# Will this change to a Trainium2 kernel pass its check?

The kernel runs 3 model parts in a row (vitl, musicgen, llama1b) on the 8 cores of one Trainium2 chip. It is written with Tile and Bass and kept as a source tree under src/, which a build step joins into one file. The check builds it, runs it in the instruction-level simulator with the race detector on, and compares the outputs with a reference. The source before the change passes.

## The change

~~~diff
--- a/src/common/vectors.py
+++ b/src/common/vectors.py
@@ -10,10 +10,8 @@
             self.at[name] = slice(n, n + src.shape[1])
             n += src.shape[1]
     def load(self, engine):
-        with self.k.section(f"{self.layer}_vectors") as s:
-            for name, src in self.spec:
-                s.sp(engine.dma_start(out=self.raw[:, self.at[name]], in_=src, allow_slow_non_contiguous=True), 16)
-            s.rest(self.raw)
+        for name, src in self.spec:
+            engine.dma_start(out=self.raw[:, self.at[name]], in_=src, allow_slow_non_contiguous=True)
     def widen(self):
         with self.k.section(f"{self.layer}_widen") as s:
             s.dve(self.k.nc.vector.tensor_copy(out=self.wide[:], in_=self.raw[:]))
--- a/src/schedule.py
+++ b/src/schedule.py
@@ -40,67 +40,53 @@
 def stages(k, v, m, l, outs):
     first, second = k.half
     x, llama = k.x, l.loads()
-    products = [vitl_mlp.products(v), *mg_prepare.products(m)]
-    v.first.load(k.nc.scalar)
-    vitl_enter.load(k, v)
-    consts.build(k)
-    k.stream.pump(v.loads(), "vitl_load")
-    vitl_enter.load_own(k, v)
-    v.vec.load(k.nc.sync)
-    m.vec.load(k.nc.sync)
-    l.vec.load(k.nc.sync)
-    k.stream.pump(m.loads(), "mg_load")
-    k.stream.pump(llama[0:2], "llama_load0")
-    consts.preload(k, F.Exp)
-    vitl_enter.norm(k, v)
-    v.first.widen()
-    vitl_enter.flip(k, v)
-    vitl_enter.heads(k, v, 0)
-    vitl_enter.heads(k, v, 1)
+    enter(k, v, m, l, llama)
     vitl_attn.rows(k, v, 0)
     vitl_attn.mix(k, v, 0)
     x.scatter_half(first)
     vitl_attn.rows(k, v, 1)
-    fold.products(k, "fold", products)
+    fold.products(k, "vitl_fold", [vitl_mlp.products(v)])
+    v.vec.widen()
+    fold.biases(k, "vitl_fold_out", [vitl_mlp.products(v)])
     vitl_own.after_attention(k, v, 0)
     x.normed(first)
-    v.vec.widen()
-    m.vec.widen()
-    fold.biases(k, "fold_out", products)
     vitl_mlp.prepare(k, v)
     vitl_attn.mix(k, v, 1)
     x.scatter_half(second)
     consts.preload(k, F.Sigmoid)
+    fold.products(k, "mg_fold", mg_prepare.products(m))
     k.stream.pump(llama[2:4], "llama_load2", behind=[first.norm])
     vitl_mlp.up(k, v, 0)
     vitl_mlp.down(k, v, 0)
     x.scatter_half(first)
     vitl_own.after_attention(k, v, 1)
     x.normed(second)
-    mg_prepare.heads(k, m)
+    m.vec.widen()
+    fold.biases(k, "mg_fold_out", mg_prepare.products(m))
     vitl_own.result(k, v, 0)
     x.normed(first)
     x.result(first, first.rows, 6)
+    mg_prepare.heads(k, m)
     vitl_mlp.up(k, v, 1)
-    vitl_mlp.down(k, v, 1)
-    x.scatter_half(second)
     consts.preload(k, F.Exp)
     k.stream.pump(llama[4:6], "llama_load4", behind=[first.norm])
     mg_attn.rows(k, m, 0)
+    vitl_mlp.down(k, v, 1)
+    x.scatter_half(second)
     mg_attn.mix(k, m, 0)
     x.scatter_half(first)
     vitl_own.result(k, v, 1)
     x.normed(second)
     x.result(second, second.rows, 6)
-    mg_prepare.source(k, m)
     mg_own.after_attention(k, m, 0)
     x.normed(first)
+    mg_prepare.source(k, m)
     mg_prepare.later(k, m)
     mg_attn.rows(k, m, 1)
+    k.stream.pump(llama[6:9], "llama_load6", behind=[first.norm])
+    mg_cross.rows(k, m, 0)
     mg_attn.mix(k, m, 1)
     x.scatter_half(second)
-    k.stream.pump(llama[6:9], "llama_load6", behind=[first.norm])
-    mg_cross.rows(k, m, 0)
     mg_cross.mix(k, m, 0)
     x.scatter_half(first)
     mg_own.after_attention(k, m, 1)
@@ -109,12 +95,11 @@
     mg_own.after_cross(k, m, 0)
     x.normed(first)
     mg_cross.rows(k, m, 1)
-    mg_cross.mix(k, m, 1)
-    x.scatter_half(second)
-    consts.preload(k, F.Gelu_apprx_tanh)
     k.stream.pump(llama[9:12], "llama_load9", behind=[first.norm])
     store(k, outs[0], 1, second.rows)
     mg_mlp.up(k, m, 0)
+    mg_cross.mix(k, m, 1)
+    x.scatter_half(second)
     mg_mlp.down(k, m, 0)
     x.scatter_half(first)
     mg_own.after_cross(k, m, 1)
@@ -123,10 +108,10 @@
     mg_own.result(k, m, 0)
     x.result(first, first.rows1, 4)
     mg_mlp.up(k, m, 1)
+    consts.preload(k, F.Silu)
+    llama_rows.flip(k, l)
     mg_mlp.down(k, m, 1)
     x.scatter_half(second)
-    consts.preload(k, F.Silu)
-    llama_rows.flip(k, l)
     llama_rows.pick(k, l)
     store(k, outs[1], 0, first.rows1)
     llama_rows.scale(k, l)
@@ -142,4 +127,21 @@
         x.gather(6 + q, l.y[q][:], l.all[:, q, :])
     for q in (0, 1):
         k.nc.sync.dma_start(out=outs[2][:, 1024 * q : 1024 * q + 1024], in_=l.all[:, q, :])
+def enter(k, v, m, l, llama):
+    v.first.load(k.nc.scalar)
+    vitl_enter.load(k, v)
+    consts.build(k)
+    k.stream.pump(v.loads(), "vitl_load")
+    v.vec.load(k.nc.scalar)
+    k.stream.pump(m.loads(), "mg_load")
+    k.stream.pump(llama[0:2], "llama_load0")
+    consts.preload(k, F.Exp)
+    vitl_enter.norm(k, v)
+    vitl_enter.load_own(k, v)
+    m.vec.load(k.nc.gpsimd)
+    l.vec.load(k.nc.gpsimd)
+    v.first.widen()
+    vitl_enter.flip(k, v)
+    vitl_enter.heads(k, v, 0)
+    vitl_enter.heads(k, v, 1)
 
--- a/src/vitl/enter.py
+++ b/src/vitl/enter.py
@@ -9,10 +9,10 @@
         k.nc.sync.dma_start(out=p.x[c][:], in_=p.ins["x"][128 * c : 128 * c + 128, :])
 def load_own(k, p):
     nc = k.nc
-    pid = nc.sync.partition_id()
+    pid = nc.gpsimd.partition_id()
     for c in range(4):
         rows = p.ins["x"][96 * c : 96 * c + 96, :]
-        nc.sync.dma_start(out=p.xown[c // 2][12 * (c % 2) : 12 * (c % 2) + 12, :], in_=rows[k.ds(pid * 12, 12), :])
+        nc.gpsimd.dma_start(out=p.xown[c // 2][12 * (c % 2) : 12 * (c % 2) + 12, :], in_=rows[k.ds(pid * 12, 12), :])
 def norm(k, p):
     nc = k.nc
     with k.section("vitl_norm") as s:
~~~

## Review

The diff removes the section around the vector loads in src/common/vectors.py and reorders src/schedule.py widely. In the main hunk, how does the unchanged schedule order folds, heads, ups, downs and mixes, and what does it import?

~~~text
$ cat -n src/schedule.py | sed -n '1,80p'
1	import concourse.bass as bass
2	from concourse import mybir
3	from src.common import consts, fold
4	from src.common.core import Core
5	from src.common.exchange import Exchange
6	from src.common.ops import F
7	from src.common.stream import Stream
8	from src.common.work import Attn, Half
9	from src.llama1b import down as llama_down
10	from src.llama1b import gate as llama_gate
11	from src.llama1b import rows as llama_rows
12	from src.llama1b.plan import Plan as LlamaPlan
13	from src.musicgen import attn as mg_attn
14	from src.musicgen import cross as mg_cross
15	from src.musicgen import mlp as mg_mlp
16	from src.musicgen import own as mg_own
17	from src.musicgen import prepare as mg_prepare
18	from src.musicgen.plan import Plan as MgPlan
19	from src.vitl import attn as vitl_attn
20	from src.vitl import enter as vitl_enter
21	from src.vitl import mlp as vitl_mlp
22	from src.vitl import own as vitl_own
23	from src.vitl.plan import Plan as VitlPlan
24	E = mybir.EngineType
25	def store(k, out, h, rows):
26	    for t in (0, 1):
27	        at = 96 * (2 * h + t)
28	        k.nc.sync.dma_start(out=out[at : at + 96, :], in_=rows[:, t, :])
29	def run(tc, ins, outs):
30	    k = Core(tc, ins, outs)
31	    k.ds = bass.ds
32	    k.stream = Stream(k)
33	    k.half = [Half(k, h) for h in (0, 1)]
34	    k.attn = Attn(k)
35	    v, m, l = VitlPlan(k), MgPlan(k), LlamaPlan(k)
36	    k.x = Exchange(k, [t for w in k.half for t in (*w.recv, w.norm, w.rows, w.rows1)])
37	    with tc.manual_schedule(engines={E.Activation, E.DVE, E.Pool, E.SP}):
38	        stages(k, v, m, l, outs)
39	    k.x.close()
40	def stages(k, v, m, l, outs):
41	    first, second = k.half
42	    x, llama = k.x, l.loads()
43	    products = [vitl_mlp.products(v), *mg_prepare.products(m)]
44	    v.first.load(k.nc.scalar)
45	    vitl_enter.load(k, v)
46	    consts.build(k)
47	    k.stream.pump(v.loads(), "vitl_load")
48	    vitl_enter.load_own(k, v)
49	    v.vec.load(k.nc.sync)
50	    m.vec.load(k.nc.sync)
51	    l.vec.load(k.nc.sync)
52	    k.stream.pump(m.loads(), "mg_load")
53	    k.stream.pump(llama[0:2], "llama_load0")
54	    consts.preload(k, F.Exp)
55	    vitl_enter.norm(k, v)
56	    v.first.widen()
57	    vitl_enter.flip(k, v)
58	    vitl_enter.heads(k, v, 0)
59	    vitl_enter.heads(k, v, 1)
60	    vitl_attn.rows(k, v, 0)
61	    vitl_attn.mix(k, v, 0)
62	    x.scatter_half(first)
63	    vitl_attn.rows(k, v, 1)
64	    fold.products(k, "fold", products)
65	    vitl_own.after_attention(k, v, 0)
66	    x.normed(first)
67	    v.vec.widen()
68	    m.vec.widen()
69	    fold.biases(k, "fold_out", products)
70	    vitl_mlp.prepare(k, v)
71	    vitl_attn.mix(k, v, 1)
72	    x.scatter_half(second)
73	    consts.preload(k, F.Sigmoid)
74	    k.stream.pump(llama[2:4], "llama_load2", behind=[first.norm])
75	    vitl_mlp.up(k, v, 0)
76	    vitl_mlp.down(k, v, 0)
77	    x.scatter_half(first)
78	    vitl_own.after_attention(k, v, 1)
79	    x.normed(second)
80	    mg_prepare.heads(k, m)
~~~

Lines 43, 64 and 69 of src/schedule.py show one shared products list and a single fold, and lines 1 to 23 give the imports. The diff splits that fold into two pairs of calls. Which PSUM bank does src/common/fold.py give to products and biases?

~~~text
$ cat -n src/common/fold.py | sed -n '1,60p'
1	from src.common.ops import A, group
2	def products(k, name, parts):
3	    nc, bank = k.nc, k.banks[k.FOLD_BANK]
4	    with k.section(name) as s:
5	        col = 0
6	        for weights, vec, bias, out, more in parts:
7	            for w in weights:
8	                for m in range(w.shape[2] // 128):
9	                    group(k, s, bank[:, col : col + 1], [(w[:, j, 128 * m : 128 * m + 128], vec.bf16(bias)[:, j : j + 1]) for j in range(8)])
10	                    col += 1
11	            s.rest(*weights, vec.raw)
12	        s.rest(bank)
13	def biases(k, name, parts):
14	    nc, bank, col = k.nc, k.banks[k.FOLD_BANK], 0
15	    with k.section(name) as s:
16	        for weights, vec, bias, out, more in parts:
17	            src = bank[:, col : col + out.shape[1]]
18	            col += out.shape[1]
19	            if more is None:
20	                s.dve(nc.vector.tensor_copy(out=out[:], in_=src))
21	            else:
22	                s.dve(nc.vector.tensor_tensor(out=out[:], in0=src, in1=vec[more], op=A.add))
23	                s.rest(vec.wide)
24	            s.ends(s.dve, out)
25	        s.rest(bank)
26	def scale(k, name, weights, vec, gain):
27	    with k.section(name) as s:
28	        for w in weights:
29	            for j in range(8):
30	                s.dve(k.nc.vector.tensor_scalar(out=w[:, j, :], in0=w[:, j, :], scalar1=vec[gain][:, j : j + 1], scalar2=None, op0=A.mult))
31	            s.ends(s.dve, w)
32	        s.rest(vec.wide)
~~~

Lines 3 to 12 and 14 to 18 of src/common/fold.py show both calls on k.banks[k.FOLD_BANK] from column 0. The sums of the new mg_fold have to stay in that bank until mg_fold_out, across vitl_mlp.up, vitl_mlp.down and vitl_own.after_attention. Which lines of src/ take a PSUM bank, and which numbers do they use?

~~~text
$ grep -rnE 'banks|_BANK|bank\(|BANK' src
src/vitl/mlp.py:28:                    src = k.banks.of(w.h, m // 2, 1)[:, 192 * (i % 2) : 192 * (i % 2) + 192]
src/vitl/mlp.py:32:        s.rest(w.norm, w.hT, p.up, p.bgate, p.bup, *p.gate, k.consts.ident, *k.banks.half(h))
src/vitl/mlp.py:37:        s.rest(w.hidT, p.down, *k.banks.half(h))
src/vitl/attn.py:7:        s.rest(w.qT, *(k.half[i].kT for i in (0, 1)), *k.attn.rows(), *k.banks.half(h))
src/vitl/attn.py:12:        s.rest(*k.attn.probs, *k.attn.flipT, *(k.half[i].v for i in (0, 1)), w.mixT, p.wo, p.first.wide, k.consts.ident, *k.banks.half(h))
src/vitl/enter.py:1:from src.common.banks import b16
src/vitl/enter.py:35:            lo, hi = (b16(k.banks[2 * c + i]) for i in (0, 1))
src/vitl/enter.py:47:        s.rest(*p.n, p.hT, p.first.wide, k.consts.ident, *k.banks.t[0:6])
src/vitl/enter.py:54:        s.rest(w.qT, w.kT, w.v, p.hT, p.wq, p.wk, p.wv, p.first.wide, k.banks.of(h, 0, 1), k.banks.of(h, 1, 1))
src/musicgen/cross.py:15:        s.rest(w.norm, w.hT, w.qT, p.cq, p.cbias, p.kT, *k.attn.rows(), k.consts.ident, *k.banks.half(h))
src/musicgen/cross.py:20:        s.rest(*k.attn.probs, *k.attn.flipT, p.v, w.mixT, p.co, p.zero, k.consts.ident, *k.banks.half(h))
src/musicgen/mlp.py:15:        s.rest(w.norm, w.hT, p.up, p.ubias, k.consts.ident, *k.banks.half(h))
src/musicgen/mlp.py:20:        s.rest(w.hidT, p.down, *k.banks.half(h))
src/musicgen/attn.py:14:        s.rest(w.norm, w.hT, w.qT, w.kT, w.v, p.wq, p.wk, p.wv, p.bias, k.consts.ident, *k.banks.half(h))
src/musicgen/attn.py:18:        s.rest(w.qT, w.kT, *([k.half[0].kT] if h else []), *k.attn.rows(), k.consts.ident, k.consts.mask, *k.banks.half(h))
src/musicgen/attn.py:23:        s.rest(*k.attn.probs, *k.attn.flipT, *(k.half[i].v for i in range(h + 1)), w.mixT, p.wo, p.bias, k.consts.ident, *k.banks.half(h))
src/musicgen/prepare.py:1:from src.common.banks import b16
src/musicgen/prepare.py:5:    nc, bank = k.nc, k.banks[k.FOLD_BANK]
src/common/flip.py:1:from src.common.banks import b16
src/common/flip.py:6:        bank = b16(k.banks.of(w.h, t, 0))
src/common/mix.py:1:from src.common.banks import b16
src/common/mix.py:10:        bank, vs = k.banks.of(w.h, t, 1), values(t)
src/common/mix.py:24:    bank, n = b16(k.banks.of(w.h, t, 0)), vs[0][1]
src/common/mix.py:37:    left, right = k.banks.of(w.h, t, 0), k.banks.of(w.h, t, 1)
src/common/owner.py:6:    banks = [k.banks.of(w.h, 0, i)[0:OWN, :] for i in (0, 1)]
src/common/owner.py:7:    for bank, cols in zip(banks, LR):
src/common/owner.py:11:        for bank, cols in zip(banks, LR):
src/common/owner.py:15:    return banks
src/common/owner.py:16:def top_part(k, s, w, banks, done):
src/common/owner.py:20:        a = s.act(nc.scalar.activation(out=w.top[:, LR[i]], in_=banks[i], func=F.Copy))
src/common/owner.py:23:def own_norm(k, s, w, banks, eps, low):
src/common/owner.py:26:    stat = s.dve(nc.vector.bn_stats(out=m.raw[0:OWN, 0, :], in_=banks[0]))
src/common/owner.py:28:    top = top_part(k, s, w, banks, lambda i: (pe.sem, pe.n) if i else (dve.sem, stat))
src/common/owner.py:30:    s.dve(nc.vector.bn_stats(out=m.raw[0:OWN, 1, :], in_=banks[1]))
src/common/owner.py:34:    n = s.dve(nc.vector.tensor_scalar(out=w.yn[:, LEFT], in0=banks[0], scalar1=m.mv[0:OWN, 0:1], scalar2=m.rs[0:OWN, 0:1], op0=A.subtract, op1=A.mult))
src/common/owner.py:36:    a = s.act(nc.scalar.activation(out=w.yn[:, RIGHT], in_=banks[1], func=F.Identity, bias=m.rs[0:OWN, 1:2], scale=m.rs[0:OWN, 0:1]))
src/common/owner.py:40:        s.dve(nc.vector.tensor_tensor(out=w.low[:, LEFT], in0=banks[0], in1=w.top[:, LEFT], op=A.subtract))
src/common/owner.py:42:        s.dve(nc.vector.tensor_tensor(out=w.low[:, RIGHT], in0=banks[1], in1=w.top[:, RIGHT], op=A.subtract))
src/common/owner.py:45:        banks = sum_rows(k, s, w, residual)
src/common/owner.py:48:            top_part(k, s, w, banks, lambda i: (pe.sem, n))
(65 lines in all)
~~~

The result printed the banks taken in vitl, musicgen and part of common: most through k.banks.half(h) or k.banks.of, src/musicgen/prepare.py line 5 through k.FOLD_BANK as the fold does; no definition of half or of is among the printed lines. They are sought in src/common/banks.py: which bank numbers do half and of return?

~~~text
$ cat -n src/common/banks.py | sed -n '1,40p'
1	from src.common.ops import BF16, F32
2	class Banks:
3	    def __init__(self, nc):
4	        self.t = [nc.alloc_psum_tensor(f"bank{i}", [128, 512], F32) for i in range(8)]
5	    def of(self, half, tile, i):
6	        return self.t[4 * half + 2 * tile + i]
7	    def half(self, half):
8	        return self.t[4 * half : 4 * half + 4]
9	    def __getitem__(self, i):
10	        return self.t[i]
11	def b16(bank):
12	    return bank[:].bitcast(BF16)
~~~

The number behind the name used at src/common/fold.py line 3 is needed: which lines of src/ set or use FOLD_BANK?

~~~text
$ grep -rnE FOLD_BANK src
src/musicgen/prepare.py:5:    nc, bank = k.nc, k.banks[k.FOLD_BANK]
src/common/core.py:33:    FOLD_BANK = 3
src/common/fold.py:3:    nc, bank = k.nc, k.banks[k.FOLD_BANK]
src/common/fold.py:14:    nc, bank, col = k.nc, k.banks[k.FOLD_BANK], 0
~~~

FOLD_BANK is 3 at src/common/core.py line 33, and src/common/banks.py lines 6 and 8 put bank 3 inside half(0), as of(0, 1, 1). In the diff vitl_mlp.up and vitl_mlp.down for half 0 stand between mg_fold and mg_fold_out. Do they write columns of bank 3, and through which shared helper?

~~~text
$ cat -n src/vitl/mlp.py | sed -n '1,45p'
1	from src.common.flip import flip_half
2	from src.common import fold
3	from src.common.mlp import down_half, up_half
4	from src.common.ops import A, F
5	from src.vitl.config import GATE
6	def products(p):
7	    return [p.up], p.vec, "b_m", p.bup, "bup"
8	def prepare(k, p):
9	    with k.section("vitl_gate_bias") as s:
10	        s.dve(k.nc.vector.tensor_scalar(out=p.bgate[:], in0=p.bup[:], scalar1=GATE, scalar2=None, op0=A.mult))
11	        s.rest(p.bup, p.bgate)
12	    fold.scale(k, "vitl_scale", [p.up], p.vec, "g_m")
13	def up(k, p, h):
14	    w, nc, freed = k.half[h], k.nc, {}
15	    with k.section(f"vitl_up{h}") as s:
16	        d, a = flip_half(k, s, w)
17	        nc.tensor.wait_ge(s.dve.sem, d)
18	        nc.tensor.wait_ge(s.act.sem, a)
19	        def act(s, w, m, bank):
20	            gate = p.gate[m % 2]
21	            nc.scalar.wait_ge(s.pe.sem, s.pe.n)
22	            if m >= 2:
23	                nc.scalar.wait_ge(s.dve.sem, freed[m - 2])
24	            n = s.act(nc.scalar.activation(out=gate[:], in_=bank, func=F.Sigmoid, bias=p.bgate[:, m : m + 1], scale=GATE))
25	            if m % 2:
26	                nc.vector.wait_ge(s.act.sem, n)
27	                for i in (m - 1, m):
28	                    src = k.banks.of(w.h, m // 2, 1)[:, 192 * (i % 2) : 192 * (i % 2) + 192]
29	                    freed[i] = s.dve(nc.vector.scalar_tensor_tensor(out=w.hidT[:, i, :], in0=src, scalar=p.bup[:, i : i + 1], in1=p.gate[i % 2][:], op0=A.add, op1=A.mult))
30	        up_half(k, s, w, p.up, act)
31	        s.ends(s.dve, w.hidT)
32	        s.rest(w.norm, w.hT, p.up, p.bgate, p.bup, *p.gate, k.consts.ident, *k.banks.half(h))
33	def down(k, p, h):
34	    w = k.half[h]
35	    with k.section(f"vitl_down{h}") as s:
36	        down_half(k, s, w, p.down)
37	        s.rest(w.hidT, p.down, *k.banks.half(h))
~~~

Line 4 of src/common/fold.py opens a section and line 12 rests bank; src/vitl/mlp.py line 37 rests k.banks.half(h). The common half of the mlp path likely stands in src/common/mlp.py. Which tiles and columns does it write for half 0?

~~~text
$ cat -n src/common/mlp.py | sed -n '1,50p'
1	from src.common.mix import send_tile
2	from src.common.ops import group, tile
3	def up_half(k, s, w, weight, act):
4	    for pair in (0, 1):
5	        bank = k.banks.of(w.h, pair, 1)
6	        for i in (0, 1):
7	            m = 2 * pair + i
8	            group(k, s, bank[:, 192 * i : 192 * i + 192], [(weight[:, j, 128 * m : 128 * m + 128], w.hT[:, j, :]) for j in range(8)])
9	        for i in (0, 1):
10	            act(s, w, 2 * pair + i, bank[:, 192 * i : 192 * i + 192])
11	def down_half(k, s, w, weight):
12	    for t in (0, 1):
13	        send_tile(k, s, w, t, [(w.hidT[:, m, tile(t)], weight[:, m, :]) for m in range(4)])
~~~

src/musicgen/prepare.py line 5 also takes k.FOLD_BANK, and the diff calls its products for the fold and moves heads and source. How many columns does mg_fold fill, which bias tiles does mg_fold_out write, and who else uses the bank there?

~~~text
$ cat -n src/musicgen/prepare.py | sed -n '1,60p'
1	from src.common.banks import b16
2	from src.common import fold
3	from src.common.ops import F, group
4	def source(k, p):
5	    nc, bank = k.nc, k.banks[k.FOLD_BANK]
6	    with k.section("mg_source") as s:
7	        b = b16(bank)
8	        for j in range(6):
9	            n = s.pe(nc.tensor.transpose(b[:, 128 * j : 128 * j + 128], p.mem[:, j::6], k.consts.ident[:]))
10	        nc.scalar.wait_ge(s.pe.sem, n)
11	        n = s.act(nc.scalar.activation(out=p.memT[:].rearrange("p j t -> p (j t)"), in_=b[:, 0:768], func=F.Copy))
12	        nc.tensor.wait_ge(s.act.sem, n)
13	        group(k, s, bank[:, 0:128], [(p.ck[:, j, :], p.memT[:, j, :]) for j in range(6)])
14	        n = group(k, s, bank[:, 128:256], [(p.memT[:, j, :], p.cv[:, j, :]) for j in range(6)])
15	        nc.vector.wait_ge(s.pe.sem, n)
16	        s.dve(nc.vector.tensor_copy(out=p.kT[:], in_=bank[:, 0:128]))
17	        s.dve(nc.vector.tensor_copy(out=p.v[:], in_=bank[:, 128:256]))
18	        s.dve(nc.vector.memset(p.zero[:], 0.0))
19	        s.rest(p.mem, p.memT, p.ck, p.cv, p.kT, p.v, p.zero, k.consts.ident, bank)
20	def products(p):
21	    return [([p.wq, p.wk, p.wv], p.vec, "b_a", p.bias, None), ([p.cq], p.vec, "b_c", p.cbias, None), ([p.up], p.vec, "b_m", p.ubias, None)]
22	def heads(k, p):
23	    fold.scale(k, "mg_scale_a", [p.wq, p.wk, p.wv], p.vec, "g_a")
24	def later(k, p):
25	    fold.scale(k, "mg_scale_c", [p.cq], p.vec, "g_c")
26	    fold.scale(k, "mg_scale_m", [p.up], p.vec, "g_m")
~~~

Line 5 of src/common/mlp.py with pair 1 and half 0 gives bank 4*0+2*1+1 = 3, and line 8 writes columns 0 to 383 of it before mg_fold_out. The scratch k.attn of src/schedule.py line 34 is used by mg_cross.rows before mg_attn.mix in the diff: does src/common/work.py keep one copy of probs for both halves?

~~~text
$ cat -n src/common/work.py | sed -n '1,50p'
1	from src.common.norm import Moments
2	from src.common.ops import BF16, F32, HALF, OWN, TILE
3	class Half:
4	    def __init__(self, k, h):
5	        place, self.h = k.arena.place, h
6	        tiles = lambda region, name: [place(region, f"{name}{2 * h + t}", [TILE, 1024], BF16, at=(2 * h + t) * 2048) for t in (0, 1)]
7	        self.send, self.recv = tiles("send", "send"), tiles("recv", "recv")
8	        self.rows = place("vitl_rows", f"vitl_rows{h}", [TILE, 2, 1024], BF16)
9	        self.rows1 = place("mg_rows", f"mg_rows{h}", [TILE, 2, 1024], BF16)
10	        self.norm = place("norm", f"norm{h}", [TILE, 2, 1024], BF16)
11	        self.hT = place("hT", f"hT{h}", [128, 8, HALF], BF16)
12	        self.qT = place("heads", f"qT{h}", [128, HALF], BF16)
13	        self.kT = place("heads", f"kT{h}", [128, HALF], BF16)
14	        self.v = place("heads", f"v{h}", [TILE, 2, 128], BF16)
15	        self.mixT = place("heads", f"mixT{h}", [128, HALF], BF16)
16	        self.hidT = place("hid", f"hidT{h}", [128, 4, HALF], BF16)
17	        self.yn = place("send", f"yn{h}", [OWN, 1024], BF16, at=4096 * h)
18	        self.top = place("own", f"top{h}", [OWN, 1024], BF16)
19	        self.low = place("own", f"low{h}", [OWN, 1024], BF16)
20	        self.moments = Moments(k, "const", f"m{h}")
21	class Attn:
22	    def __init__(self, k):
23	        place = k.arena.place
24	        self.probs = [place("probs", f"probs{t}", [TILE, 2, 384], BF16) for t in (0, 1)]
25	        self.flipT = [place("flipT", f"flipT{t}", [128, 768], BF16) for t in (0, 1)]
26	        self.peak, self.total, self.inv = ([place("const", f"{n}{t}", [TILE, 2], F32) for t in (0, 1)] for n in ("peak", "total", "inv"))
27	    def rows(self):
28	        return *self.probs, *self.peak, *self.total, *self.inv
~~~

src/vitl/mlp.py lines 15 and 32 open a section and rest the banks, but nothing read so far says what that orders. src/common/core.py holds FOLD_BANK and likely section. Does a section order accesses to one tile from different sections, so that an overwrite of bank 3 is ordered rather than racing?

~~~text
$ cat -n src/common/core.py | sed -n '1,70p'
1	from concourse import mybir
2	from src.common.arena import Arena
3	from src.common.banks import Banks
4	ENGINES = ("pe", "act", "dve", "pool", "sp")
5	SETS = 8
6	class Count:
7	    def __init__(self, sem):
8	        self.sem, self.n = sem, 0
9	    def __call__(self, ins, by=1):
10	        ins.then_inc(self.sem, by)
11	        self.n += by
12	        return self.n
13	class Section:
14	    def __init__(self, core, name):
15	        self.core, self.name, self.done, self.others = core, name, {}, []
16	        turn = core.turn % SETS
17	        core.turn += 1
18	        self.pe, self.act, self.dve, self.pool, self.sp = (Count(s) for s in core.sets[turn])
19	    def __enter__(self):
20	        self.guard = self.core.tc.tile_critical(name=self.name, done=self.done)
21	        self.guard.__enter__()
22	        return self
23	    def ends(self, count, *tensors):
24	        self.done.setdefault((count.sem, count.n), []).extend(t[:] for t in tensors)
25	    def rest(self, *tensors):
26	        self.others += [t[:] for t in tensors]
27	    def __exit__(self, *exc):
28	        for count in (self.pe, self.act, self.dve, self.pool, self.sp):
29	            if count.n:
30	                self.done.setdefault((count.sem, count.n), []).extend(self.others)
31	        return self.guard.__exit__(*exc)
32	class Core:
33	    FOLD_BANK = 3
34	    def __init__(self, tc, ins, outs):
35	        self.tc, self.nc, self.ins, self.outs = tc, tc.nc, ins, outs
36	        self.arena, self.banks = Arena(tc.nc), Banks(tc.nc)
37	        self.sets = [[tc.alloc_semaphore(f"s{i}_{e}") for e in ENGINES] for i in range(SETS)]
38	        self.turn = 0
39	    def section(self, name):
40	        return Section(self, name)
41	    def tensors_of(self, *views, but=()):
42	        found = {v.tensor.name: v.tensor for v in (x[:] for x in views)}
43	        for t in but:
44	            found.pop(t[:].tensor.name, None)
45	        return list(found.values())
~~~

Sections rest through tile_critical (src/common/core.py lines 20 and 30), and src/common/work.py line 24 indexes probs by tile, not half. The diff also moves pumps ahead of vitl_mlp.down(1), mg_attn.mix(1) and mg_cross.mix(1). Where do the plans put the weights?

~~~text
$ grep -rnE 'place\(.*"(w|up|down|gate|ring|stream|slot|co|cq)|def loads|loads|REGION|"(hid|probs|norm|vitl_rows)":|place\(f?"[a-z_]*(weight|w[0-9]|slot|llama|ring)|def place|raw = |wide = ' src
src/vitl/plan.py:8:        self.wq, self.wk, self.wv = (a.place(f"vitl_{n}", f"vitl_{n}", [128, 8, 128], BF16) for n in ("wq", "wk", "wv"))
src/vitl/plan.py:23:        self.bup = a.place("const", "vitl_up_bias", [128, 4], F32)
src/vitl/plan.py:24:        self.bgate = a.place("const", "vitl_gate_bias", [128, 4], F32)
src/vitl/plan.py:25:    def loads(self):
src/musicgen/plan.py:7:        self.wq, self.wk, self.wv, self.cq = (a.place(f"mg_{n}", f"mg_{n}", [128, 8, 128], BF16) for n in ("wq", "wk", "wv", "cq"))
src/musicgen/plan.py:9:        self.wo, self.co = (a.place(f"mg_{n}", f"mg_{n}", [128, 1024], BF16) for n in ("wo", "co"))
src/musicgen/plan.py:16:        self.bias = a.place("const", "mg_bias", [128, 3], F32)
src/musicgen/plan.py:17:        self.cbias = a.place("const", "mg_cbias", [128, 1], F32)
src/musicgen/plan.py:18:        self.ubias = a.place("const", "mg_ubias", [128, 4], F32)
src/musicgen/plan.py:19:        self.zero = a.place("const", "mg_zero", [128, 1], F32)
src/musicgen/plan.py:22:    def loads(self):
src/schedule.py:42:    x, llama = k.x, l.loads()
src/schedule.py:47:    k.stream.pump(v.loads(), "vitl_load")
src/schedule.py:52:    k.stream.pump(m.loads(), "mg_load")
src/common/norm.py:4:        self.raw = k.arena.place(region, f"{name}_raw", [128, 2, 6], F32)
src/common/arena.py:14:    "norm": 4 * 2 * KB,
src/common/arena.py:18:    "probs": 2 * 1536,
src/common/arena.py:20:    "hid": 2 * 1536,
src/common/arena.py:42:    def place(self, region, name, shape, dtype, at=None):
src/common/work.py:26:        self.peak, self.total, self.inv = ([place("const", f"{n}{t}", [TILE, 2], F32) for t in (0, 1)] for n in ("peak", "total", "inv"))
src/common/stream.py:7:    def pump(self, loads, name, depth=RING, behind=()):
src/common/stream.py:15:            for i, (tensor, dst, src) in enumerate(piece for load in loads for piece in pieces(*load)):
src/common/consts.py:5:        place = lambda name, shape, dtype=BF16: k.arena.place("const", name, shape, dtype)
src/common/vectors.py:6:        self.raw = k.arena.place("const", f"{layer}_raw", [128, width], BF16)
src/common/vectors.py:7:        self.wide = k.arena.place("const", f"{layer}_wide", [128, width], F32)
src/build.py:181:    def place(name):
src/llama1b/plan.py:8:        pieces = lambda n, shape: [a.place(f"llama_{n}", f"llama_{n}{i}", shape, BF16, at=8192 * i) for i in range(4)]
src/llama1b/plan.py:10:        hid = lambda name, shape, dtype=BF16: a.place("llama_hid", f"l_{name}", shape, dtype)
src/llama1b/plan.py:17:        self.scale = a.place("const", "l_scale", [ROWS, 4], F32)
src/llama1b/plan.py:28:    def loads(self):
~~~

The printed place lines name vitl_wq, mg_wq and llama_ regions with different strings; region offsets stay unread, so shared bytes are not excluded. Another open point is the pump of src/common/stream.py line 7, which the diff moves relative to down and mix. On which engine and semaphore does it run, and what does behind order?

~~~text
$ cat -n src/common/stream.py | sed -n '1,50p'
1	RING = 12
2	PIECE = 1024
3	class Stream:
4	    def __init__(self, core):
5	        self.core, self.next = core, 0
6	        self.ring = [core.tc.alloc_semaphore(f"load{i}") for i in range(RING)]
7	    def pump(self, loads, name, depth=RING, behind=()):
8	        nc, tc = self.core.nc, self.core.tc
9	        sems = [self.ring[(self.next + i) % RING] for i in range(depth)]
10	        self.next += depth
11	        done, raised = {}, dict.fromkeys(sems, 0)
12	        with tc.tile_critical(name=name, done=done):
13	            if behind:
14	                nc.sync.keepalive_nop([nc.sync.lower_ap(t[:]) for t in behind])
15	            for i, (tensor, dst, src) in enumerate(piece for load in loads for piece in pieces(*load)):
16	                sem = sems[i % depth]
17	                if raised[sem]:
18	                    nc.sync.wait_ge(sem, raised[sem])
19	                raised[sem] += 16
20	                nc.sync.dma_start(out=dst, in_=src).then_inc(sem, 16)
21	                done[(sem, raised[sem])] = [tensor[:], *(t[:] for t in behind)]
22	def pieces(tensor, src):
23	    shape = tensor.shape
24	    cols = min(PIECE, shape[-1])
25	    if len(shape) == 2:
26	        for at in range(0, shape[1], cols):
27	            yield tensor, tensor[:, at : at + cols], src[:, at : at + cols]
28	        return
29	    rows = PIECE // cols
30	    for j in range(0, shape[1], rows):
31	        end = min(j + rows, shape[1])
32	        for at in range(0, shape[2], cols):
33	            yield tensor, tensor[:, j:end, at : at + cols], src[:, j:end, at : at + cols]
~~~

src/common/stream.py lines 12 to 21 show nc.sync as the issuing queue, waits per ring semaphore, and keepalive_nop on the behind tiles; what that lowers to was not read. Region offsets, the bodies of the rows and mix functions and the exchange code also stay unread. Do the outputs differ from the reference because mg_fold's sums and the probs are overwritten before use?

## Verdict

1. The change splits the fold and puts vitl_mlp.up and down of half 0 between mg_fold and mg_fold_out. 2. Before, schedule.py lines 64 to 69 kept products and biases together, with only after_attention, normed and widens between; FOLD_BANK was not rested by half 0's MLP in that span. 3. FOLD_BANK is 3 (core.py line 33). mg_fold fills eight columns if q, k, v and cq give one each (plan.py line 7) and up gives four (ubias, plan.py line 18), starting at column 0 (fold.py lines 5 to 10). 4. For half 0 and pair 1, mlp.py line 5 takes bank 4*0+2*1+1 = 3, and line 8 writes columns 0 to 383. The sums are lost; mg_fold_out (fold.py lines 17 to 22) copies foreign values into bias, cbias and ubias. 5. Both sections rest the same bank (fold.py lines 12 and 25, vitl/mlp.py line 32), so the accesses are likely ordered: no race, and the bank is written memory of the same tensor. 6. A second loss: probs is indexed by tile (work.py line 24), and mg_cross.rows(0) rests it between mg_attn.rows(1) and mg_attn.mix(1); likely mix reads cross probabilities. The same would hold for mg_cross.rows(1) only if rows followed before its mix, which they do not. 7. Open: vector loads outside a section, queue moves to gpsimd, exchange order, and region offsets for moved llama pumps. They weigh less than step 4.

Forecast: wrong values.

## The check

~~~text
tile_stack_vitl_musicgen_llama1b.py: 37 modules, 1124 lines
Relative error of output 0 in the simulator: 3.859e-03
Relative error of output 1 in the simulator: 8.256e-01
Relative error of output 2 in the simulator: 7.805e-01
E   AssertionError: relative error 8.255711e-01 > 2e-2 in output 1
E   assert 0.8255710884049942 < 0.02
1 failed
~~~

## Finding the cause

The run printed relative error 8.256e-01 in output 1 and 3.859e-03 in output 0, so the vitl output holds and the musicgen one does not. Step 6 of the verdict took mix for a reader of probs without lines. Which lines of src/ write or read probs, flipT, total and inv?

~~~text
$ grep -rnE 'probs|\.inv|\.total|flipT' src
src/vitl/attn.py:12:        s.rest(*k.attn.probs, *k.attn.flipT, *(k.half[i].v for i in (0, 1)), w.mixT, p.wo, p.first.wide, k.consts.ident, *k.banks.half(h))
src/vitl/plan.py:18:        self.gate = [a.place("flipT", f"vitl_gate{t}", [128, 192], F32, at=1536 * t) for t in (0, 1)]
src/musicgen/cross.py:20:        s.rest(*k.attn.probs, *k.attn.flipT, p.v, w.mixT, p.co, p.zero, k.consts.ident, *k.banks.half(h))
src/musicgen/attn.py:23:        s.rest(*k.attn.probs, *k.attn.flipT, *(k.half[i].v for i in range(h + 1)), w.mixT, p.wo, p.bias, k.consts.ident, *k.banks.half(h))
src/common/mix.py:15:                ins = nc.tensor.matmul(bank[r, 0:TILE], lhsT=v[0:n, r], rhs=b.flipT[t][0:n, col : col + TILE], start=i == 0, stop=i == len(vs) - 1)
src/common/mix.py:28:            ins = nc.tensor.transpose(bank[0:n, col : col + TILE], b.probs[t][:, head, n * i : n * i + n], k.consts.ident[0:TILE, 0:TILE])
src/common/mix.py:32:        return s.act.sem, s.act(nc.scalar.activation(out=b.flipT[t][0:n, 0:cols], in_=bank[0:n, 0:cols], func=F.Copy))
src/common/mix.py:34:    return s.dve.sem, s.dve(nc.vector.tensor_copy(out=b.flipT[t][0:n, 0:cols], in_=bank[0:n, 0:cols]))
src/common/arena.py:18:    "probs": 2 * 1536,
src/common/arena.py:19:    "flipT": 2 * 1536,
src/common/work.py:24:        self.probs = [place("probs", f"probs{t}", [TILE, 2, 384], BF16) for t in (0, 1)]
src/common/work.py:25:        self.flipT = [place("flipT", f"flipT{t}", [128, 768], BF16) for t in (0, 1)]
src/common/work.py:26:        self.peak, self.total, self.inv = ([place("const", f"{n}{t}", [TILE, 2], F32) for t in (0, 1)] for n in ("peak", "total", "inv"))
src/common/work.py:28:        return *self.probs, *self.peak, *self.total, *self.inv
src/common/softmax.py:27:            exp[t] = s.act(nc.scalar.activation(out=b.probs[t][:, head, 0 : width[t]], in_=k.banks.of(w.h, t, head)[0:TILE, 0 : width[t]], func=F.Exp,
src/common/softmax.py:28:                                                bias=b.peak[t][:, head : head + 1], scale=1.0, accum_out=b.total[t][:, head : head + 1]))
src/common/softmax.py:31:        r = s.dve(nc.vector.reciprocal(out=b.inv[t][:], in_=b.total[t][:]))
src/common/softmax.py:34:            p = b.probs[t][:, head, 0 : width[t]]
src/common/softmax.py:35:            s.dve(nc.vector.tensor_scalar(out=p, in0=p, scalar1=b.inv[t][:, head : head + 1], scalar2=None, op0=A.mult))
src/common/softmax.py:36:        s.ends(s.dve, b.probs[t])
~~~

The calls around mg_cross.rows(0) decide which state is overwritten: what does src/musicgen/cross.py compute in rows before mix, and for which tiles?

~~~text
$ cat -n src/musicgen/cross.py | sed -n '1,25p'
1	from src.common.flip import flip_half
2	from src.common.mix import mix_half
3	from src.common.project import q_and_k
4	from src.common.softmax import softmax_half
5	from src.musicgen.config import SOURCE
6	def rows(k, p, h):
7	    w, nc = k.half[h], k.nc
8	    with k.section(f"mg_cross_rows{h}") as s:
9	        d, a = flip_half(k, s, w)
10	        nc.tensor.wait_ge(s.dve.sem, d)
11	        nc.tensor.wait_ge(s.act.sem, a)
12	        q_and_k(k, s, w, lambda j: w.hT[:, j, :], p.cq, None, p.cbias[:], None)
13	        nc.tensor.wait_ge(s.dve.sem, s.dve.n)
14	        softmax_half(k, s, w, lambda t: [(p.kT, SOURCE)])
15	        s.rest(w.norm, w.hT, w.qT, p.cq, p.cbias, p.kT, *k.attn.rows(), k.consts.ident, *k.banks.half(h))
16	def mix(k, p, h):
17	    w = k.half[h]
18	    with k.section(f"mg_cross_mix{h}") as s:
19	        mix_half(k, s, w, lambda t: [(p.v, SOURCE)], p.co, p.zero[:])
20	        s.rest(*k.attn.probs, *k.attn.flipT, p.v, w.mixT, p.co, p.zero, k.consts.ident, *k.banks.half(h))
~~~

For the self-attention pair: what do rows and mix of src/musicgen/attn.py leave in, and take from, the scratch tiles of k.attn for half 1?

~~~text
$ cat -n src/musicgen/attn.py | sed -n '1,30p'
1	from src.common.flip import flip_half
2	from src.common.mix import mix_half
3	from src.common.project import q_and_k, values
4	from src.common.softmax import softmax_half
5	def rows(k, p, h):
6	    w, nc = k.half[h], k.nc
7	    with k.section(f"mg_heads{h}") as s:
8	        d, a = flip_half(k, s, w)
9	        nc.tensor.wait_ge(s.dve.sem, d)
10	        nc.tensor.wait_ge(s.act.sem, a)
11	        hT = lambda j: w.hT[:, j, :]
12	        q_and_k(k, s, w, hT, p.wq, p.wk, p.bias[:, 0:1], p.bias[:, 1:2])
13	        values(k, s, w, hT, p.wv)
14	        s.rest(w.norm, w.hT, w.qT, w.kT, w.v, p.wq, p.wk, p.wv, p.bias, k.consts.ident, *k.banks.half(h))
15	    with k.section(f"mg_rows{h}") as s:
16	        before = [(k.half[0].kT, 192)] if h else []
17	        softmax_half(k, s, w, lambda t: before + [(w.kT, 96 * t + 96)], causal=True)
18	        s.rest(w.qT, w.kT, *([k.half[0].kT] if h else []), *k.attn.rows(), k.consts.ident, k.consts.mask, *k.banks.half(h))
19	def mix(k, p, h):
20	    w = k.half[h]
21	    with k.section(f"mg_mix{h}") as s:
22	        mix_half(k, s, w, lambda t: [(k.half[c // 2].v[:, c % 2, :], 96) for c in range(2 * h + t + 1)], p.wo, p.bias[:, 2:3])
23	        s.rest(*k.attn.probs, *k.attn.flipT, *(k.half[i].v for i in range(h + 1)), w.mixT, p.wo, p.bias, k.consts.ident, *k.banks.half(h))
~~~

How do the calls from vitl_attn.rows(1) to mg_cross.rows(1) stand in the changed src/schedule.py?

~~~text
$ cat -n src/schedule.py | sed -n '40,119p'
40	def stages(k, v, m, l, outs):
41	    first, second = k.half
42	    x, llama = k.x, l.loads()
43	    enter(k, v, m, l, llama)
44	    vitl_attn.rows(k, v, 0)
45	    vitl_attn.mix(k, v, 0)
46	    x.scatter_half(first)
47	    vitl_attn.rows(k, v, 1)
48	    fold.products(k, "vitl_fold", [vitl_mlp.products(v)])
49	    v.vec.widen()
50	    fold.biases(k, "vitl_fold_out", [vitl_mlp.products(v)])
51	    vitl_own.after_attention(k, v, 0)
52	    x.normed(first)
53	    vitl_mlp.prepare(k, v)
54	    vitl_attn.mix(k, v, 1)
55	    x.scatter_half(second)
56	    consts.preload(k, F.Sigmoid)
57	    fold.products(k, "mg_fold", mg_prepare.products(m))
58	    k.stream.pump(llama[2:4], "llama_load2", behind=[first.norm])
59	    vitl_mlp.up(k, v, 0)
60	    vitl_mlp.down(k, v, 0)
61	    x.scatter_half(first)
62	    vitl_own.after_attention(k, v, 1)
63	    x.normed(second)
64	    m.vec.widen()
65	    fold.biases(k, "mg_fold_out", mg_prepare.products(m))
66	    vitl_own.result(k, v, 0)
67	    x.normed(first)
68	    x.result(first, first.rows, 6)
69	    mg_prepare.heads(k, m)
70	    vitl_mlp.up(k, v, 1)
71	    consts.preload(k, F.Exp)
72	    k.stream.pump(llama[4:6], "llama_load4", behind=[first.norm])
73	    mg_attn.rows(k, m, 0)
74	    vitl_mlp.down(k, v, 1)
75	    x.scatter_half(second)
76	    mg_attn.mix(k, m, 0)
77	    x.scatter_half(first)
78	    vitl_own.result(k, v, 1)
79	    x.normed(second)
80	    x.result(second, second.rows, 6)
81	    mg_own.after_attention(k, m, 0)
82	    x.normed(first)
83	    mg_prepare.source(k, m)
84	    mg_prepare.later(k, m)
85	    mg_attn.rows(k, m, 1)
86	    k.stream.pump(llama[6:9], "llama_load6", behind=[first.norm])
87	    mg_cross.rows(k, m, 0)
88	    mg_attn.mix(k, m, 1)
89	    x.scatter_half(second)
90	    mg_cross.mix(k, m, 0)
91	    x.scatter_half(first)
92	    mg_own.after_attention(k, m, 1)
93	    x.normed(second)
94	    store(k, outs[0], 0, first.rows)
95	    mg_own.after_cross(k, m, 0)
96	    x.normed(first)
97	    mg_cross.rows(k, m, 1)
98	    k.stream.pump(llama[9:12], "llama_load9", behind=[first.norm])
99	    store(k, outs[0], 1, second.rows)
100	    mg_mlp.up(k, m, 0)
101	    mg_cross.mix(k, m, 1)
102	    x.scatter_half(second)
103	    mg_mlp.down(k, m, 0)
104	    x.scatter_half(first)
105	    mg_own.after_cross(k, m, 1)
106	    x.normed(second)
107	    l.vec.widen()
108	    mg_own.result(k, m, 0)
109	    x.result(first, first.rows1, 4)
110	    mg_mlp.up(k, m, 1)
111	    consts.preload(k, F.Silu)
112	    llama_rows.flip(k, l)
113	    mg_mlp.down(k, m, 1)
114	    x.scatter_half(second)
115	    llama_rows.pick(k, l)
116	    store(k, outs[1], 0, first.rows1)
117	    llama_rows.scale(k, l)
118	    llama_gate.gate(k, l)
119	    mg_own.result(k, m, 1)
~~~

src/common/mlp.py line 13 sends through send_tile of src/common/mix.py, not read so far. Which banks and which shared tiles do its functions write and read per half, given that mg_fold will have to avoid bank 3 while half 0 is sent?

~~~text
$ cat -n src/common/mix.py | sed -n '1,55p'
1	from src.common.banks import b16
2	from src.common.ops import A, F, LEFT, RIGHT, TILE, tile
3	def mix_half(k, s, w, values, wo, bias):
4	    nc, b = k.nc, k.attn
5	    flipped, mixed = {}, {}
6	    for t in (0, 1):
7	        flipped[t] = flip_rows(k, s, w, t, values(t))
8	    for t in (0, 1):
9	        (nc.tensor).wait_ge(*flipped[t])
10	        bank, vs = k.banks.of(w.h, t, 1), values(t)
11	        for head in (0, 1):
12	            r = slice(64 * head, 64 * head + 64)
13	            for i, (v, n) in enumerate(vs):
14	                col = (head * len(vs) + i) * TILE
15	                ins = nc.tensor.matmul(bank[r, 0:TILE], lhsT=v[0:n, r], rhs=b.flipT[t][0:n, col : col + TILE], start=i == 0, stop=i == len(vs) - 1)
16	        m = s.pe(ins)
17	        nc.vector.wait_ge(s.pe.sem, m)
18	        mixed[t] = s.dve(nc.vector.tensor_scalar(out=w.mixT[:, tile(t)], in0=bank[:, 0:TILE], scalar1=bias, scalar2=None, op0=A.add))
19	    for t in (0, 1):
20	        nc.tensor.wait_ge(s.dve.sem, mixed[t])
21	        send_tile(k, s, w, t, [(w.mixT[:, tile(t)], wo[:])])
22	def flip_rows(k, s, w, t, vs):
23	    nc, b = k.nc, k.attn
24	    bank, n = b16(k.banks.of(w.h, t, 0)), vs[0][1]
25	    for head in (0, 1):
26	        for i in range(len(vs)):
27	            col = (head * len(vs) + i) * TILE
28	            ins = nc.tensor.transpose(bank[0:n, col : col + TILE], b.probs[t][:, head, n * i : n * i + n], k.consts.ident[0:TILE, 0:TILE])
29	    p, cols = s.pe(ins), 2 * len(vs) * TILE
30	    if t == 0:
31	        nc.scalar.wait_ge(s.pe.sem, p)
32	        return s.act.sem, s.act(nc.scalar.activation(out=b.flipT[t][0:n, 0:cols], in_=bank[0:n, 0:cols], func=F.Copy))
33	    nc.vector.wait_ge(s.pe.sem, p)
34	    return s.dve.sem, s.dve(nc.vector.tensor_copy(out=b.flipT[t][0:n, 0:cols], in_=bank[0:n, 0:cols]))
35	def send_tile(k, s, w, t, pairs):
36	    nc = k.nc
37	    left, right = k.banks.of(w.h, t, 0), k.banks.of(w.h, t, 1)
38	    for bank, cols in ((left, LEFT), (right, RIGHT)):
39	        for i, (lhsT, rhs) in enumerate(pairs):
40	            ins = nc.tensor.matmul(bank[0:TILE, :], lhsT=lhsT, rhs=rhs[:, cols], start=i == 0, stop=i == len(pairs) - 1)
41	        n = s.pe(ins)
42	    nc.scalar.wait_ge(s.pe.sem, n - 1)
43	    s.act(nc.scalar.activation(out=w.send[t][:, LEFT], in_=left[0:TILE, :], func=F.Copy))
44	    nc.vector.wait_ge(s.pe.sem, n)
45	    s.dve(nc.vector.tensor_copy(out=w.send[t][:, RIGHT], in_=right[0:TILE, :]))
46	    s.ends(s.act, w.send[t])
47	    s.ends(s.dve, w.send[t])
~~~

src/common/softmax.py line 27 writes probs and src/common/mix.py line 28 reads it; changed src/schedule.py lines 85 to 90 run mg_cross.rows(0) before mg_attn.mix(1), so that loss is established. Lines 112 and 113 move llama_rows.flip ahead of mg_mlp.down(1): what does flip read, and which banks and tiles does it fill?

~~~text
$ cat -n src/llama1b/rows.py | sed -n '1,60p'
1	from src.common.ops import A, F, group
2	from src.llama1b.config import EPS, ROWS, WIDTH
3	def pick(k, p):
4	    for t in (0, 1):
5	        k.nc.sync.dma_start(out=p.picked[48 * t : 48 * t + 48, :], in_=p.rows[1:96:2, t, :])
6	def flip(k, p):
7	    nc, gains = k.nc, (p.vec["g0"], p.vec["g1"])
8	    with k.section("llama_flip") as s:
9	        for q in (0, 1):
10	            bank = k.banks[q]
11	            for j in range(4):
12	                n = group(k, s, bank[:, ROWS * j : ROWS * j + ROWS], [(p.rows[:, t, 4 * q + j :: 8], k.consts.odd[:, t, :]) for t in (0, 1)])
13	            (nc.vector if q == 0 else nc.scalar).wait_ge(s.pe.sem, n)
14	            for half in (0, 1):
15	                for j in range(4):
16	                    i, src = 4 * q + j, bank[:, ROWS * j : ROWS * j + ROWS]
17	                    dst, g = p.hT[:, 8 * half + i, :], gains[half][:, i : i + 1]
18	                    if q == 0:
19	                        s.dve(nc.vector.tensor_scalar(out=dst, in0=src, scalar1=g, scalar2=None, op0=A.mult))
20	                    else:
21	                        s.act(nc.scalar.activation(out=dst, in_=src, func=F.Identity, bias=0.0, scale=g))
22	        s.ends(s.dve, p.hT)
23	        s.ends(s.act, p.hT)
24	        s.rest(p.rows, k.consts.odd, p.vec.wide, k.banks[0], k.banks[1])
25	def scale(k, p):
26	    nc = k.nc
27	    with k.section("llama_scale") as s:
28	        n = s.act(nc.scalar.activation(out=p.act[:], in_=p.picked[:], func=F.Square, accum_out=p.scale[:, 0:1]))
29	        nc.vector.wait_ge(s.act.sem, n)
30	        n = s.dve(nc.vector.tensor_scalar(out=p.scale[:, 1:2], in0=p.scale[:, 0:1], scalar1=1.0 / WIDTH, scalar2=EPS, op0=A.mult, op1=A.add))
31	        nc.gpsimd.wait_ge(s.dve.sem, n)
32	        s.pool(nc.gpsimd.tensor_tensor(out=p.scale[:, 2:3], in0=p.scale[:, 1:2], in1=k.consts.power[0:ROWS, :], op=A.pow))
33	        s.rest(k.consts.power, p.picked, p.act, p.scale)
~~~

The tiles filled by flip at line 112 of the changed schedule must outlive mg_mlp.down(1) at line 113. In which regions does src/llama1b/plan.py place them?

~~~text
$ cat -n src/llama1b/plan.py | sed -n '1,40p'
1	from src.common.ops import BF16, F32
2	from src.common.vectors import Vectors, over_channels
3	from src.llama1b.config import ROWS
4	class Plan:
5	    def __init__(self, k):
6	        a, ins = k.arena, k.ins
7	        self.ins = {n.removeprefix("llama1b_"): ins[n] for n in ins if n.startswith("llama1b_")}
8	        pieces = lambda n, shape: [a.place(f"llama_{n}", f"llama_{n}{i}", shape, BF16, at=8192 * i) for i in range(4)]
9	        self.gate, self.up, self.down = pieces("gate", [128, 4, 1024]), pieces("up", [128, 4, 1024]), pieces("down", [128, 2, 2048])
10	        hid = lambda name, shape, dtype=BF16: a.place("llama_hid", f"l_{name}", shape, dtype)
11	        self.hT = hid("hT", [128, 16, ROWS])
12	        self.hid = hid("hid", [ROWS, 1024])
13	        self.hidT = hid("hidT", [128, 8, ROWS])
14	        self.act = hid("act", [ROWS, 1024], F32)
15	        self.picked = hid("picked", [ROWS, 1024])
16	        self.y = [a.place("hid", f"l_y{q}", [12, 1024], BF16, at=0) if q == 0 else hid("y1", [12, 1024]) for q in (0, 1)]
17	        self.scale = a.place("const", "l_scale", [ROWS, 4], F32)
18	        w = k.half[0]
19	        self.rows, self.send, self.recv, self.all = w.rows1, w.send, w.recv, w.norm
20	        g = self.ins["g_m"]
21	        self.vec = Vectors(k, "llama", [("g0", over_channels(g[0:1024])), ("g1", over_channels(g[1024:2048]))])
22	    def wide(self, name):
23	        w = self.ins[name]
24	        for half in (0, 1):
25	            rows = w[1024 * half : 1024 * half + 1024, :].rearrange("(p j) e -> p j e", j=8)
26	            for q in (0, 4):
27	                yield rows[:, q : q + 4, :]
28	    def loads(self):
29	        rows = self.ins["w_down"][:, :].rearrange("(m p) e -> p m e", p=128)
30	        both = [x for pair in zip(zip(self.gate, self.wide("w_gate")), zip(self.up, self.wide("w_up"))) for x in pair]
31	        return both + [(t, rows[:, 2 * i : 2 * i + 2, :]) for i, t in enumerate(self.down)]
~~~

The region names printed so far have no offsets. Does src/common/arena.py give each region its own bytes, so that send, hid, probs and the llama_ regions cannot overlap in the moved stages?

~~~text
$ cat -n src/common/arena.py | sed -n '1,60p'
1	from src.common.ops import BF16, F32
2	SIZE = {BF16: 2, F32: 4}
3	BASE, END = 16512, 229344
4	KB = 1024
5	WEIGHTS = {
6	    "vitl_wq": 2 * KB, "vitl_wk": 2 * KB, "vitl_wv": 2 * KB, "vitl_wo": 2 * KB,
7	    "vitl_up": 8 * KB, "vitl_down": 8 * KB,
8	    "mg_wq": 2 * KB, "mg_wk": 2 * KB, "mg_wv": 2 * KB, "mg_wo": 2 * KB,
9	    "mg_cq": 2 * KB, "mg_ck": 1536, "mg_cv": 1536, "mg_co": 2 * KB,
10	    "mg_up": 8 * KB, "mg_down": 8 * KB,
11	    "llama_gate": 32 * KB, "llama_up": 32 * KB, "llama_down": 32 * KB,
12	}
13	WORK = {
14	    "norm": 4 * 2 * KB,
15	    "hT": 2 * 3 * KB,
16	    "send": 4 * 2 * KB,
17	    "recv": 4 * 2 * KB,
18	    "probs": 2 * 1536,
19	    "flipT": 2 * 1536,
20	    "hid": 2 * 1536,
21	    "heads": 3840,
22	    "own": 4 * 2 * KB,
23	    "const": 4 * KB,
24	}
25	def _ends(start, sizes):
26	    out = {}
27	    for name, size in sizes.items():
28	        out[name] = (start, start + size)
29	        start += size
30	    return out, start
31	PLAN, _w = _ends(0, WEIGHTS)
32	_work, _top = _ends(_w, WORK)
33	PLAN |= _work
34	PLAN["vitl_entry"] = PLAN["llama_down"]
35	PLAN["vitl_rows"] = (PLAN["vitl_wq"][0], PLAN["vitl_wo"][1])
36	PLAN["mg_rows"] = (PLAN["mg_wq"][0], PLAN["mg_wo"][1])
37	PLAN["llama_hid"] = (PLAN["vitl_up"][0], PLAN["vitl_down"][1])
38	assert BASE + _top <= END, BASE + _top - END
39	class Arena:
40	    def __init__(self, nc):
41	        self.nc, self.used = nc, {}
42	    def place(self, region, name, shape, dtype, at=None):
43	        lo, hi = PLAN[region]
44	        size = SIZE[dtype]
45	        for n in shape[1:]:
46	            size *= n
47	        if at is None:
48	            at = self.used.get(region, 0)
49	            self.used[region] = at + (size + 31) // 32 * 32
50	        assert lo + at + size <= hi, (region, name, at, size, hi - lo)
51	        return self.nc.alloc_sbuf_tensor_at(name, list(shape), dtype, offset=BASE + lo + at)
~~~

Regions in src/common/arena.py get consecutive ranges except vitl_entry, vitl_rows, mg_rows and llama_hid at lines 34 to 37, and src/llama1b/rows.py lines 10 to 22 use banks 0 and 1 and keep results in hT. Does output 1 come right once bank 3 and probs hold each producer's values until the reader has taken them?

The check reports relative error 8.256e-01 in output 1 and 7.805e-01 in output 2, with output 0 right. Two reorderings in src/schedule.py destroy values before use. First, mg_fold at line 57 leaves its sums in bank 3 (src/common/core.py line 33), and vitl_mlp.up(0) at line 59 overwrites columns 0 to 383 of that bank (src/common/mlp.py lines 5 and 8); vitl_mlp.down(0) writes it again (src/common/mix.py lines 37 and 40). mg_fold_out at line 65 then turns foreign values into the musicgen biases. Second, mg_attn.rows(1) at line 85 fills probs, mg_cross.rows(0) at line 87 overwrites the same tiles (src/common/softmax.py line 27), and mg_attn.mix(1) at line 88 reads them (src/common/mix.py line 28).

~~~diff
--- a/src/schedule.py
+++ b/src/schedule.py
@@ -54,11 +54,11 @@
     vitl_attn.mix(k, v, 1)
     x.scatter_half(second)
     consts.preload(k, F.Sigmoid)
-    fold.products(k, "mg_fold", mg_prepare.products(m))
     k.stream.pump(llama[2:4], "llama_load2", behind=[first.norm])
     vitl_mlp.up(k, v, 0)
     vitl_mlp.down(k, v, 0)
     x.scatter_half(first)
+    fold.products(k, "mg_fold", mg_prepare.products(m))
     vitl_own.after_attention(k, v, 1)
     x.normed(second)
     m.vec.widen()
@@ -84,9 +84,9 @@
     mg_prepare.later(k, m)
     mg_attn.rows(k, m, 1)
     k.stream.pump(llama[6:9], "llama_load6", behind=[first.norm])
-    mg_cross.rows(k, m, 0)
     mg_attn.mix(k, m, 1)
     x.scatter_half(second)
+    mg_cross.rows(k, m, 0)
     mg_cross.mix(k, m, 0)
     x.scatter_half(first)
     mg_own.after_attention(k, m, 1)
~~~

The build likely succeeds, and outputs 1 and 2 likely come within 2e-2 of the reference, since bank 3 holds the fold sums until mg_fold_out and probs holds the self-attention probabilities until mg_attn.mix(1) has read them. Output 0 likely stays near 3.859e-03. The check likely passes.

~~~text
tile_stack_vitl_musicgen_llama1b.py: 37 modules, 1124 lines
Relative error of output 0 in the simulator: 3.859e-03
Relative error of output 1 in the simulator: 5.936e-03
Relative error of output 2 in the simulator: 6.979e-03
1 passed
~~~

The fix was run again with one part left out at a time (lines of the changed kernel):
- src/schedule.py:57: not needed, the check passes without it.
- src/schedule.py:62: needed; without it: E   AssertionError: relative error 7.783437e-01 > 2e-2 in output 1
- src/schedule.py:87: needed; without it: E   AssertionError: relative error 2.969309e-01 > 2e-2 in output 1
- src/schedule.py:90: needed; without it: E   concourse.bass_interp.WorkerRaceCondition: Worker process crashed during simulation: 1 (exit code 1), 2 (exit code 1), 3 (exit code 1), 4 (exit code 1), 5 (exit code 1), 6 (exit code 1), 7 (exit c

What is left of the fix, which passes:

~~~diff
--- a/src/schedule.py
+++ b/src/schedule.py
@@ -59,6 +59,7 @@
     vitl_mlp.up(k, v, 0)
     vitl_mlp.down(k, v, 0)
     x.scatter_half(first)
+    fold.products(k, "mg_fold", mg_prepare.products(m))
     vitl_own.after_attention(k, v, 1)
     x.normed(second)
     m.vec.widen()
@@ -84,9 +85,9 @@
     mg_prepare.later(k, m)
     mg_attn.rows(k, m, 1)
     k.stream.pump(llama[6:9], "llama_load6", behind=[first.norm])
-    mg_cross.rows(k, m, 0)
     mg_attn.mix(k, m, 1)
     x.scatter_half(second)
+    mg_cross.rows(k, m, 0)
     mg_cross.mix(k, m, 0)
     x.scatter_half(first)
     mg_own.after_attention(k, m, 1)
~~~

## Why

The changed kernel gave wrong values in outputs 1 and 2. In src/schedule.py, mg_fold left its sums in bank 3, where vitl_mlp.up(0) wrote columns 0 to 383 and vitl_mlp.down(0) wrote again before mg_fold_out read them. Separately, mg_cross.rows(0) wrote into probs between mg_attn.rows(1) and mg_attn.mix(1). Without the mg_fold after down(0), output 1 had error 7.783437e-01; with mg_cross.rows(0) kept before that mix as well as after it, 2.969309e-01. With both cured, the check passed, even with the early mg_fold kept; the runs do not separate up's writes from down's. In the versions that passed, the last writer of the summed columns before each bias read was their own fold, and the last rows stage before each mix was its own; the failing change broke both.

Read before the verdict: src/schedule.py:1-80, src/common/fold.py:1-60, src/common/banks.py:1-40, src/vitl/mlp.py:1-45, src/common/mlp.py:1-50, src/musicgen/prepare.py:1-60, src/common/work.py:1-50, src/common/core.py:1-70, src/common/stream.py:1-50.
